# Will this change to a Trainium2 kernel pass its check?

The kernel runs 3 model parts in a row (w2v, aftf, olmo1) on the 8 cores of one Trainium2 chip. It is written with Tile and Bass and kept as a source tree under src/, which a build step joins into one file. The check builds it, runs it in the instruction-level simulator with the race detector on, and compares the outputs with a reference. The source before the change passes.

## The change

~~~diff
--- a/src/aftf/mix.py
+++ b/src/aftf/mix.py
@@ -10,13 +10,13 @@
     for k in range(8):
         step = nc.tensor.matmul(ps, lhsT=a[w][:, k, :], rhs=x[:, k], start=k == 0 and bias_row is None, stop=k == 7)
     return ps, s.pe.tick(step)
-def flip(K, s, bank, src, dst, ready):
-    nc, ps = K.nc, K.A.half(bank)
+def flip(K, s, ps, src, dst, ready):
+    nc = K.nc
     s.pe.wait(ready)
     for r in range(4):
         step = nc.tensor.transpose(ps[:, 128 * r : 128 * r + 128], src[:, 128 * r : 128 * r + 128], K.A["ident"][:, :])
     s.dve.wait(s.pe.tick(step))
-    return s.dve.tick(nc.vector.tensor_copy(dst[:, :, :], ps[:, 0:512].rearrange("p (r f) -> p r f", r=4)))
+    return s.dve.tick(nc.vector.tensor_copy(dst[:, :, :], ps.rearrange("p (r f) -> p r f", r=4)))
 def weigh(K, s, bank, src, ready):
     nc = K.nc
     s.pe.wait(ready)
@@ -37,15 +37,15 @@
         v, full = project(K, s, 1, "wv2")
         s.dve.wait(full, heavy)
         both = s.dve.tick(nc.vector.scalar_tensor_tensor(out=hvT[:, :], in0=v, scalar=vec[:, BV : BV + 1], in1=heT[:, :], op0=ALU.add, op1=ALU.mult))
-        he = flip(K, s, 4, heT, heN, heavy)
+        he = flip(K, s, a.half(3)[:, 0:512], heT, heN, heavy)
         q, full = project(K, s, 2, "wq2")
         s.act.wait(full)
         gate = s.act.tick(nc.scalar.activation(out=sig[:, :], in_=q, func=ACTF.Sigmoid, bias=vec[:, BQ : BQ + 1], scale=1.0))
-        hv = flip(K, s, 5, hvT, hvN, both)
-        s.dve.wait(weigh(K, s, 6, heN, he))
-        part = s.dve.tick(nc.vector.reciprocal(rden[:, :], a.bank(6)))
-        s.dve.wait(weigh(K, s, 7, hvN, hv), part)
-        part = s.dve.tick(nc.vector.tensor_tensor(out=rden[:, :], in0=rden[:, :], in1=a.bank(7), op=ALU.mult))
+        hv = flip(K, s, a.half(3)[:, 512:1024], hvT, hvN, both)
+        s.dve.wait(weigh(K, s, 4, heN, he))
+        part = s.dve.tick(nc.vector.reciprocal(rden[:, :], a.bank(4)))
+        s.dve.wait(weigh(K, s, 5, hvN, hv), part)
+        part = s.dve.tick(nc.vector.tensor_tensor(out=rden[:, :], in0=rden[:, :], in1=a.bank(5), op=ALU.mult))
         s.dve.wait(part, gate)
         dst = a["mix2_s"][:, :, :].rearrange("p s (h i) -> p h s i", h=2)
         for h in range(2):
@@ -53,6 +53,6 @@
             step = nc.vector.tensor_tensor(out=dst[:, h], in0=two(rden), in1=two(sig), op=ALU.mult)
         s.dve.tick(step)
         s.last(s.pe, a["x1_d"], a["wk2"], a["wv2"], a["wq2"], a["bkrow"], a["ones"], a["ident"], a["nearT"])
-        s.last(s.dve, heT, hvT, sig, heN, hvN, rden, a["mix2_s"], vec, m, *a.pair)
+        s.last(s.dve, heT, hvT, sig, heN, hvN, rden, a["mix2_s"], vec, m, *a.pair[0:3])
         s.last(s.act, heT, sig, vec, m, a.pair[1])
 
--- a/src/aftf/near.py
+++ b/src/aftf/near.py
@@ -13,7 +13,7 @@
             s.pool.wait(ready)
             masked.append(s.pool.tick(nc.gpsimd.affine_select(out=diag, in_=diag, pattern=[[-1, 128]], compare_op=ALU.is_ge, fill=0.0, base=0, channel_multiplier=1)))
         for r in range(4):
-            ps = a.half(6 + r % 2)
+            ps = a.half(4 + r % 2)
             s.pe.wait(*masked, *emptied[r - 2 : r - 1])
             for t in range(r, 4):
                 step = nc.tensor.transpose(ps[:, 128 * t : 128 * t + 128], pos[:, t, 128 * r : 128 * r + 128], a["ident"][:, :])
@@ -21,5 +21,5 @@
             emptied.append(s.dve.tick(nc.vector.tensor_copy(nearT[:, r, 128 * r : 512], ps[:, 128 * r : 512])))
         s.last(s.pe, pos, a["ident"])
         s.last(s.act, m)
-        s.last(s.dve, nearT, a.pair[3])
+        s.last(s.dve, nearT, a.pair[2])
 
--- a/src/common/mlp.py
+++ b/src/common/mlp.py
@@ -3,41 +3,56 @@
 def chunks(T):
     n = 8 if 8 * T <= 512 else 4
     return [(r, n) for r in range(0, 8, n)]
-def up(K, p, tiles=range(4)):
-    nc, a = K.nc, K.A
-    h, w, hid, T = a[p.hd], a[p.wup], a[p.hid], p.T
-    steps = [(j, r0, nr) for j in tiles for r0, nr in chunks(T)]
-    used = a.pair[0 : (min(len(steps), 4) + 1) // 2]
-    with section(K, "up_" + p.hid) as s:
-        gelus = []
-        for i, (j, r0, nr) in enumerate(steps):
-            ps = a.bank(i % 4)[:, 0 : nr * T]
-            s.pe.wait(*gelus[i - 4 : i - 3])
+class Banks:
+    def __init__(self, K, s):
+        self.K, self.s, self.i, self.emptied = K, s, 0, []
+    def take(self, n):
+        self.s.pe.wait(*self.emptied[-2:-1] if self.i > 1 else ())
+        self.i += 1
+        return self.K.A.bank(6 + (self.i - 1) % 2)[:, 0:n]
+    def give(self, mark):
+        self.emptied.append(mark)
+        return mark
+def up(K, s, p, banks, tiles):
+    nc, a, T = K.nc, K.A, p.T
+    h, w, hid = a[p.hd], a[p.wup], a[p.hid]
+    for j in tiles:
+        for r0, nr in chunks(T):
+            ps = banks.take(nr * T)
             for k in range(8):
                 cols = h[:, r0 : r0 + nr, T * k : T * k + T]
                 mm = nc.tensor.matmul(ps, lhsT=w[:, k, 128 * j : 128 * j + 128], rhs=cols, start=k == 0, stop=k == 7)
             s.act.wait(s.pe.tick(mm))
-            b = a[p.vec][:, p.bup + j : p.bup + j + 1]
-            gelus.append(s.act.tick(nc.scalar.activation(out=hid[:, j, r0 * T : r0 * T + nr * T], in_=ps, func=ACTF.Gelu_apprx_tanh, bias=b)))
-        s.last(s.pe, h, w)
-        s.last(s.act, hid, a[p.vec], *used)
-def down(K, p, tiles=range(8)):
-    nc, a = K.nc, K.A
-    w, hid, out, T = a[p.wdn], a[p.hid], a[p.ps], p.T
-    steps = [(j, r0, nr) for j in tiles for r0, nr in chunks(T)]
-    used = a.pair[2 : 2 + (min(len(steps), 4) + 1) // 2]
-    with section(K, "down_" + p.hid) as s:
-        emptied = []
-        for i, (j, r0, nr) in enumerate(steps):
-            ps = a.bank(4 + i % 4)[:, 0 : nr * T]
-            s.pe.wait(*emptied[i - 4 : i - 3])
+            b, out = a[p.vec][:, p.bup + j : p.bup + j + 1], hid[:, j, r0 * T : r0 * T + nr * T]
+            banks.give(s.act.tick(nc.scalar.activation(out=out, in_=ps, func=ACTF.Gelu_apprx_tanh, bias=b)))
+            yield
+def down(K, s, p, banks, tiles):
+    nc, a, T = K.nc, K.A, p.T
+    w, hid, out = a[p.wdn], a[p.hid], a[p.ps]
+    s.pe.wait(*banks.emptied[-1:])
+    for j in tiles:
+        for r0, nr in chunks(T):
+            ps = banks.take(nr * T)
             for k in range(4):
                 mm = nc.tensor.matmul(ps, lhsT=w[:, k, 128 * j : 128 * j + 128], rhs=hid[:, k, r0 * T : r0 * T + nr * T], start=k == 0, stop=k == 3)
-            e, copy = ((s.dve, nc.vector.tensor_copy), (s.act, nc.scalar.copy))[i % 2]
+            e, copy = ((s.dve, nc.vector.tensor_copy), (s.act, nc.scalar.copy))[banks.i % 2]
             e.wait(s.pe.tick(mm))
-            dst, src = out[:, r0 : r0 + nr, T * j : T * j + T], ps.rearrange("p (s t) -> p s t", t=T)
-            emptied.append(e.tick(copy(dst, src)))
-        s.last(s.pe, w, hid)
-        for e in (s.dve, s.act):
-            s.last(e, out, *used)
+            banks.give(e.tick(copy(out[:, r0 : r0 + nr, T * j : T * j + T], ps.rearrange("p (s t) -> p s t", t=T))))
+            yield
+def run(K, p, ups=(), downs=(), beside=None, loads=()):
+    a = K.A
+    with section(K, f"mlp_{p.hid}_{len(ups)}{len(downs)}") as s:
+        banks, other = Banks(K, s), beside and beside(K, s)
+        for n, steps in ((2, up(K, s, p, banks, ups)), (1, down(K, s, p, banks, downs))):
+            for i, _ in enumerate(steps):
+                if banks.i == 1:
+                    K.stream.put(K, s, loads, (s.pe, 1))
+                for _ in range(n if other else 0):
+                    other.step()
+        if other:
+            other.close()
+        s.last(s.pe, *([a[p.hd], a[p.wup]] if ups else []), *([a[p.wdn]] if downs else []), a[p.hid])
+        s.last(s.act, a[p.hid], *([a[p.vec]] if ups else []), a.pair[3], *([a[p.ps]] if downs else []))
+        if downs:
+            s.last(s.dve, a[p.ps], a.pair[3])
 
--- a/src/common/section.py
+++ b/src/common/section.py
@@ -16,7 +16,8 @@
                 self.engine.wait_ge(clock.sem, n)
 class Section:
     def __init__(self, nc, sems, done):
-        self.done, self.at_end = done, []
+        self.done, self.at_end, self.loads = done, [], {}
+        self.sp = Clock(nc.sync, None)
         self.clocks = [Clock(getattr(nc, e), s) for e, s in zip(ENGINES, sems)]
         self.pe, self.act, self.dve, self.pool = self.clocks
     def free(self, mark, *tensors):
--- a/src/common/stream.py
+++ b/src/common/stream.py
@@ -1,20 +1,23 @@
-from src.common.section import whole
+from src.common.section import section, whole
 RING = 4
 class Stream:
     def __init__(self, tc):
         self.ring = [tc.alloc_semaphore(f"load{i}") for i in range(RING)]
         self.turn = 0
+    def put(self, K, s, loads, *marks):
+        s.sp.wait(*marks)
+        for tensor, dst, src in loads:
+            sem = self.ring[self.turn % RING]
+            n = s.loads.get(sem.num, 0)
+            if self.turn >= RING:
+                K.nc.sync.wait_ge(sem, n)
+            s.loads[sem.num] = n + 16
+            K.nc.sync.dma_start(out=dst, in_=src).then_inc(sem, 16)
+            s.done.setdefault((sem, n + 16), []).append(whole(tensor))
+            self.turn += 1
     def issue(self, K, name, loads):
-        done, count = {}, [0] * RING
-        with K.tc.tile_critical(name="load_" + name, done=done):
-            for tensor, dst, src in loads:
-                i = self.turn % RING
-                if self.turn >= RING:
-                    K.nc.sync.wait_ge(self.ring[i], count[i])
-                count[i] += 16
-                K.nc.sync.dma_start(out=dst, in_=src).then_inc(self.ring[i], 16)
-                done.setdefault((self.ring[i], count[i]), []).append(whole(tensor))
-                self.turn += 1
+        with section(K, "load_" + name) as s:
+            self.put(K, s, loads)
 def folded(K, name, src, k=8):
     t = K.A[name]
     return t, whole(t), K.ins[src][:, :].rearrange("(p k) n -> p k n", k=k)
--- a/src/olmo1/plan.py
+++ b/src/olmo1/plan.py
@@ -3,8 +3,8 @@
 GATE_AT = (0, 46, 86, 70)
 DOWN_AT = (26, 34, 181, 143)
 PLAN = {
-    **{f"gate{i}": (GATE_AT[i] * KB, (128, 2, 8, 256), BF16, (6, 6, 12, 13)[i], 16) for i in range(4)},
-    **{f"upw{i}": (GATE_AT[i] * KB + 8 * KB, (128, 2, 8, 256), BF16, (6, 6, 12, 13)[i], 16) for i in range(4)},
+    **{f"gate{i}": (GATE_AT[i] * KB, (128, 2, 8, 256), BF16, (8, 9, 12, 13)[i], 16) for i in range(4)},
+    **{f"upw{i}": (GATE_AT[i] * KB + 8 * KB, (128, 2, 8, 256), BF16, (8, 9, 12, 13)[i], 16) for i in range(4)},
     **{f"dn{i}": (DOWN_AT[i] * KB, (128, 8, 2, 256), BF16, (15, 15, 14, 14)[i], 17) for i in range(4)},
     "z3_s": (67 * KB, (128, 16, 32), BF16, 15, 16),
     "z3_d": (135 * KB, (128, 8, 512), BF16, 15, 16),
--- a/src/schedule.py
+++ b/src/schedule.py
@@ -26,58 +26,52 @@
     load_(K, "first", load.first(K))
     load.vectors(K)
     consts.make(K)
-    load_(K, "second", load.second(K) + aftf_load.early(K))
-    load.biases(K)
-    aftf_load.vectors(K)
-    olmo1_load.vectors(K)
     with exchange.round_of(K, 8, "h0_d0", "h0_d1", "mixA_d", "mixB_d", "hA_d", "hB_d", "pA_d", "x1_d"):
+        w2v_enter.run(K, 0)
+        load.cast(K)
         for b in range(2):
-            w2v_enter.run(K, b)
             project.columns(K, w2v_enter.COLUMNS[b])
-            exchange.gather(K, a[f"h0_d{b}"][:, :, :], a[f"h0_s{b}"][:, :, :].rearrange("p k t -> p (k t)"))
+            gather_rows(K, f"h0_d{b}", f"h0_s{b}")
+            if b == 0:
+                w2v_enter.run(K, 1)
+        qkv.run(K, 0)
+        qkv.run(K, 1, load.second(K) + aftf_load.early(K))
+        load.biases(K)
         load.residual(K)
-        qkv.run(K, 0)
-        qkv.run(K, 1)
         attend.run(K, w2v.A, (0, 1))
-        exchange.scatter(K, a["mixA_d"][:, :, :], a["mixA_s"][:, :, :])
-        attend.run(K, w2v.B, (0,))
+        scatter(K, "mixA_d", "mixA_s")
+        aftf_load.vectors(K)
+        olmo1_load.vectors(K)
         aftf_load.biases(K)
         project.run(K, A)
         project.columns(K, A)
-        exchange.gather(K, a["hA_d"][:, :, :], a["hA_s"][:, :, :].rearrange("p k t -> p (k t)"))
-        attend.run(K, w2v.B, (1,))
-        exchange.scatter(K, a["mixB_d"][:, :, :], a["mixB_s"][:, :, :])
-        mlp.up(K, A)
-        load_(K, "olmo1_0", olmo1_load.gate_up(K, 0) + olmo1_load.gate_up(K, 1))
-        mlp.down(K, A)
-        exchange.scatter(K, a["pA_d"][:, :, :], a["pA_s"][:, :, :])
+        gather_rows(K, "hA_d", "hA_s")
+        mlp.run(K, A, range(4), range(8), beside=lambda K, s: attend.Attend(K, s, w2v.B, (0, 1)))
+        scatter(K, "pA_d", "pA_s")
+        scatter(K, "mixB_d", "mixB_s")
+        near.run(K)
         project.run(K, B)
+        finish.run(K, A)
+        load_(K, "aftf_late", aftf_load.late(K) + olmo1_load.gate_up(K, 0))
+        enter.run(K, a["yA"])
         project.columns(K, B)
-        exchange.gather(K, a["hB_d"][:, :, :], a["hB_s"][:, :, :].rearrange("p k t -> p (k t)"))
-        near.run(K)
-        load_(K, "aftf_late", aftf_load.late(K))
-        finish.run(K, A)
-        enter.run(K, a["yA"])
-        mlp.up(K, B, (0, 1))
+        gather_rows(K, "hB_d", "hB_s")
         project.columns(K, aftf_groups.ENTER)
-        exchange.gather(K, a["x1_d"][:, :, :], a["x1_s"][:, :, :].rearrange("p k t -> p (k t)"))
-    mlp.up(K, B, (2, 3))
+        gather_rows(K, "x1_d", "x1_s")
+    mlp.run(K, B, range(4), loads=olmo1_load.gate_up(K, 1))
     with exchange.round_of(K, 5, "y0_root", "mix2_d", "h2_d", "p2_d", "pB_d"):
+        mix.run(K)
+        scatter(K, "mix2_d", "mix2_s")
         stores.send_stripes(K, a["y0_root"], w2v.A.stripes, a["yA"])
-        mlp.down(K, B, (0, 1))
-        mix.run(K)
-        exchange.scatter(K, a["mix2_d"][:, :, :], a["mix2_s"][:, :, :])
-        mlp.down(K, B, (2, 3, 4))
+        mlp.run(K, B, downs=(0, 1, 2, 3, 4))
         project.run(K, C)
-        mlp.down(K, B, (5, 6))
+        mlp.run(K, B, downs=(5, 6))
         project.columns(K, C)
-        exchange.gather(K, a["h2_d"][:, :, :], a["h2_s"][:, :, :].rearrange("p k t -> p (k t)"))
-        mlp.down(K, B, (7,))
-        exchange.scatter(K, a["pB_d"][:, :, :], a["pB_s"][:, :, :])
-        load_(K, "olmo1_2", olmo1_load.gate_up(K, 2) + olmo1_load.gate_up(K, 3))
-        mlp.up(K, C)
-        mlp.down(K, C)
-        exchange.scatter(K, a["p2_d"][:, :, :], a["p2_s"][:, :, :])
+        gather_rows(K, "h2_d", "h2_s")
+        mlp.run(K, B, downs=(7,))
+        scatter(K, "pB_d", "pB_s")
+        mlp.run(K, C, range(4), range(8), loads=olmo1_load.gate_up(K, 2) + olmo1_load.gate_up(K, 3))
+        scatter(K, "p2_d", "p2_s")
     with exchange.round_of(K, 3, "y0_root", "y1_root", "z3_d"):
         finish.run(K, B)
         load_(K, "olmo1_4", olmo1_load.down(K, 0) + olmo1_load.down(K, 1) + olmo1_load.down(K, 2) + olmo1_load.down(K, 3))
@@ -89,7 +83,7 @@
         stores.send_stripes(K, a["y1_root"], ((0, 1), (256, 1)), a["y2"])
     down.selector(K)
     with exchange.round_of(K, 6, "res3", "hid3_d0", "hid3_d1", "hid3_d2", "hid3_d3", "y2_root"):
-        exchange.scatter(K, a["res3"][:, :, :], a["y2c"][:, :, :])
+        scatter(K, "res3", "y2c")
         for q in range(4):
             gateup.quarter(K, q)
             exchange.gather(K, a[f"hid3_d{q}"][:, :, :], a[f"hid3_s{q}"][:, :, :].rearrange("p j t -> p (j t)"))
@@ -98,4 +92,8 @@
         down.run(K)
         stores.send_columns(K, a["y2_root"], a["y3"])
     stores.store(K, 2, a["y2_root"])
+def gather_rows(K, dst, src):
+    exchange.gather(K, K.A[dst][:, :, :], K.A[src][:, :, :].rearrange("p k t -> p (k t)"))
+def scatter(K, dst, src):
+    exchange.scatter(K, K.A[dst][:, :, :], K.A[src][:, :, :])
 
--- a/src/w2v/attend.py
+++ b/src/w2v/attend.py
@@ -10,25 +10,32 @@
         stop = min(end, (q // 256 + 1) * 256)
         yield q - g.spans[b][0], q // 256, q % 256 // 32, (stop - q) // 32
         q = stop
-def run(K, g, blocks):
-    a, todo = K.A, [u for b in blocks for u in units(g, b)]
-    n = len(todo)
-    ends = {sum(u[0] <= b for u in todo): b for b in blocks}
-    with section(K, f"attend{g.name}{blocks[0]}") as s:
-        exps, scaled, flipped, copied = [], [], [], []
-        for i in range(n + 5):
-            if i < n:
-                exps.append(weigh(K, s, g, todo[i], i, exps[i - 2 : i - 1], flipped[i - 4 : i - 3]))
-            if 0 <= i - 1 < n:
-                scaled.append(scale(K, s, i - 1, exps[i - 1]))
-            if 0 <= i - 3 < n:
-                flipped.append(flip(K, s, i - 3, scaled[i - 3], copied[i - 5 : i - 4]))
-            if 0 <= i - 4 < n:
-                copied.append(copy(K, s, todo[i - 4], i - 4, flipped[i - 4]))
-            if i - 4 in ends:
-                mix(K, s, g, ends[i - 4], copied[i - 6 : i - 4])
+class Attend:
+    def __init__(self, K, s, g, blocks):
+        self.K, self.s, self.g, self.blocks, self.i = K, s, g, blocks, 0
+        self.todo = [u for b in blocks for u in units(g, b)]
+        self.ends = {sum(u[0] <= b for u in self.todo): b for b in blocks}
+        self.exps, self.scaled, self.flipped, self.copied, self.mixed = [], [], [], [], []
+    def step(self):
+        K, s, g, i, n, copied = self.K, self.s, self.g, self.i, len(self.todo), self.copied
+        if i < n:
+            self.exps.append(weigh(K, s, g, self.todo[i], i, self.exps[i - 2 : i - 1], self.flipped[i - 4 : i - 3]))
+        if 0 <= i - 1 < n:
+            self.scaled.append(scale(K, s, i - 1, self.exps[i - 1]))
+        if 0 <= i - 4 < n:
+            copied.append(copy(K, s, self.todo[i - 4], i - 4, self.flipped[i - 4]))
+        if 0 <= i - 3 < n:
+            self.flipped.append(flip(K, s, i - 3, self.scaled[i - 3], copied[-1:]))
+        if i - 4 in self.ends:
+            self.mixed.append(mix(K, s, g, self.ends[i - 4], copied[i - 6 : i - 4], self.mixed[-1:]))
+        self.i += 1
+        return self.i < n + 5
+    def close(self):
+        while self.step():
+            pass
+        s, g, a, blocks = self.s, self.g, self.K.A, self.blocks
         s.last(s.pe, a["q" + g.name], a["kT"], a["v"], a["ident"], *(a[f"p{i}"] for i in range(4)), *(a[f"pT{2 * b + e}"] for b in blocks for e in range(2)))
-        s.last(s.dve, a[f"mix{g.name}_s"], a["att1"], a.pair[2], a.pair[3])
+        s.last(s.dve, a[f"mix{g.name}_s"], a["att1"], a.pair[2])
         s.last(s.act, a.pair[0], a.pair[1], a.pair[2])
 def weigh(K, s, g, unit, i, pair_free, p_free):
     nc, a = K.nc, K.A
@@ -52,7 +59,7 @@
     s.dve.wait(s.dve.tick(nc.vector.reciprocal(st[:, 2:3], st[:, 1:2])))
     return s.dve.tick(nc.vector.tensor_scalar(out=p[:, :], in0=p[:, :], scalar1=st[:, 2:3], scalar2=None, op0=ALU.mult))
 def flip(K, s, i, ready, bank_free):
-    nc, p, ps = K.nc, K.A[f"p{i % 4}"], K.A.half(4 + i % 2)
+    nc, p, ps = K.nc, K.A[f"p{i % 4}"], K.A.half(4)
     s.pe.wait(ready, *bank_free)
     for r in range(5):
         step = nc.tensor.transpose(ps[:, 128 * r : 128 * r + 128], p[:, 128 * r : 128 * r + 128], K.A["ident"][:, :])
@@ -60,17 +67,17 @@
 def copy(K, s, unit, i, ready):
     nc, a = K.nc, K.A
     b, e, _, c = unit
-    cols = a.half(4 + i % 2)[:, 0:640].rearrange("p (r t) -> p r t", r=5)
+    cols = a.half(4)[:, 0:640].rearrange("p (r t) -> p r t", r=5)
     clock, put = (s.dve, nc.vector.tensor_copy) if i % 4 == 3 else (s.act, nc.scalar.copy)
     clock.wait(ready)
     if e is None:
         put(a[f"pT{2 * b}"][:, :, c : c + 64], cols[:, :, 0:64])
         return clock.tick(put(a[f"pT{2 * b + 1}"][:, :, c : c + 64], cols[:, :, 64:128]))
     return clock.tick(put(a[f"pT{2 * b + e}"][:, :, c : c + 128], cols))
-def mix(K, s, g, b, ready):
+def mix(K, s, g, b, ready, bank_free):
     nc, a, n = K.nc, K.A, g.spans[b][1]
-    out = a.pair[3][:, b, 0:n]
-    s.pe.wait(*ready)
+    out = a.bank(5)[:, 0:n]
+    s.pe.wait(*ready, *bank_free)
     for r in range(5):
         for e in range(2):
             rows = slice(64 * e, 64 * e + 64)
@@ -80,5 +87,8 @@
         dst = a[f"mix{g.name}_s"][:, s0 : s0 + ns, 32 * h : 32 * h + 32]
         src = out[:, c : c + 32 * ns].rearrange("p (s i) -> p s i", i=32)
         step = nc.vector.tensor_copy(dst, src)
-    s.dve.tick(step)
+    return s.dve.tick(step)
+def run(K, g, blocks):
+    with section(K, f"attend{g.name}{blocks[0]}") as s:
+        Attend(K, s, g, blocks).close()
 
--- a/src/w2v/groups.py
+++ b/src/w2v/groups.py
@@ -7,5 +7,5 @@
         T=g.mine, mix=f"mix{n}_d", w="wo1", x="x" + n, z="zg", h=f"h{n}_s", scratch="stg1", row="AB".index(n), vec="vec1", gain=GM, bias=BM, eps=EPS,
         after="bd1", bank=bank, hd=f"h{n}_d", wup="wup1", hid="hid" + n, bup=BUP, wdn="wdn1", ps=f"p{n}_s", pd=f"p{n}_d", y="y" + n, all=f"y{n}_all",
     )
-GROUP = {"A": names(A, 0), "B": names(B, 4)}
+GROUP = {"A": names(A, 0), "B": names(B, 0)}
 
--- a/src/w2v/load.py
+++ b/src/w2v/load.py
@@ -22,7 +22,8 @@
     for name, c, n in (("g_a", GA, 8), ("b_a", BA, 8), ("b_q", BQ, 1), ("b_k", BK, 1), ("b_v", BV, 1), ("g_m", GM, 8), ("b_m", BM, 8)):
         nc.scalar.dma_start(out=s[:, c : c + n], in_=i["w2v_" + name][:].rearrange("(p k) -> p k", k=n))
     nc.scalar.dma_start(out=s[:, BUP : BUP + 4], in_=i["w2v_b_up"][:].rearrange("(j p) -> p j", p=128), allow_slow_non_contiguous=True)
-    nc.gpsimd.tensor_copy(K.A["vec1"][:, 0:39], s[:, 0:39])
+def cast(K):
+    K.nc.gpsimd.tensor_copy(K.A["vec1"][:, 0:39], K.A["vec1_b"][:, 0:39])
 def biases(K):
     nc, i, a = K.nc, K.ins, K.A
     nc.scalar.dma_start(out=a["bo1"][:, :], in_=i["w2v_b_o"][:].unsqueeze(0).broadcast_to([96, 1024]))
--- a/src/w2v/plan.py
+++ b/src/w2v/plan.py
@@ -8,15 +8,15 @@
     "wk1": (123 * KB, (128, 8, 128), BF16, 0, 1),
     "wv1": (125 * KB, (128, 8, 128), BF16, 0, 1),
     "vT": (190 * KB, (128, 640), BF16, 1, 1),
-    "qA": (46 * KB, (128, 512), BF16, 1, 5),
-    "qB": (47 * KB, (128, 768), BF16, 1, 5),
-    "kT": (48 * KB + 512, (128, 1280), BF16, 1, 5),
-    "v": (51 * KB, (128, 10, 128), BF16, 1, 5),
-    "p0": (54 * KB, (128, 640), BF16, 2, 5),
-    "p1": (54 * KB + 1280, (128, 640), BF16, 2, 5),
-    "p2": (54 * KB + 2560, (128, 640), BF16, 2, 5),
-    "p3": (54 * KB + 3840, (128, 640), BF16, 2, 5),
-    **{f"pT{i}": ((164, 181)[i // 2] * KB + 4480 * (i % 2), (128, 5, 448), BF16, 2, 5) for i in range(4)},
+    "qA": (46 * KB, (128, 512), BF16, 1, 6),
+    "qB": (47 * KB, (128, 768), BF16, 1, 6),
+    "kT": (48 * KB + 512, (128, 1280), BF16, 1, 6),
+    "v": (51 * KB, (128, 10, 128), BF16, 1, 6),
+    "p0": (54 * KB, (128, 640), BF16, 2, 6),
+    "p1": (54 * KB + 1280, (128, 640), BF16, 2, 6),
+    "p2": (54 * KB + 2560, (128, 640), BF16, 2, 6),
+    "p3": (54 * KB + 3840, (128, 640), BF16, 2, 6),
+    **{f"pT{i}": ((0, 181)[i // 2] * KB + 4480 * (i % 2), (128, 5, 448), BF16, 2, 6) for i in range(4)},
     "wo1": (70 * KB, (128, 8, 1024), BF16, 0, 7),
     "wup1": (86 * KB, (128, 8, 512), BF16, 0, 9),
     "wdn1": (94 * KB, (128, 4, 1024), BF16, 0, 11),
@@ -46,7 +46,7 @@
     "bd1": (68 * KB, (96, 1024), BF16, 0, 13),
     "st1": (62 * KB + 512, (128, 2, 16), F32, 0, 1),
     "stg1": (197 * KB + 768, (128, 2, 16), F32, 4, 13),
-    "att1": (63 * KB, (128, 20, 4), F32, 2, 5),
+    "att1": (63 * KB, (128, 20, 4), F32, 2, 6),
     "zg": (64 * KB, (96, 1024), BF16, 4, 7),
 }
 
--- a/src/w2v/qkv.py
+++ b/src/w2v/qkv.py
@@ -4,11 +4,12 @@
 from src.w2v.load import BK, BQ, BV
 def parts(h, k):
     return h[:, :, 80 * k : 80 * k + 64], h[:, :, 80 * k + 64 : 80 * k + 80]
-def run(K, b):
+def run(K, b, loads=()):
     nc, a = K.nc, K.A
     h, vec, kT, v = a[f"h0_d{b}"], a["vec1"], a["kT"], a["v"]
     with section(K, f"qkv{b}") as s:
         vT = biased(K, s, a["vT"], 0, a.pair[0], BV, s.pe.tick(columns(K, a.pair[0], "wv1", h)))
+        K.stream.put(K, s, loads, vT)
         biased(K, s, kT, BLOCK * b, a.pair[1], BK, s.pe.tick(columns(K, a.pair[1], "wk1", h)))
         queries(K, s, b, s.pe.tick(columns(K, a.pair[2], "wq1", h)))
         s.pe.wait(vT)
~~~

## Review

Nothing has been printed yet beyond the diff, which moves PSUM banks (half, bank, pair), shifts SBUF offsets and lifetimes in the plans, and adds Stream.put with counts per section. This look starts from the names half, bank and pair in the hunks: where are they defined, and which other lines of src/ use them?

~~~text
$ grep -rnE 'def half|def bank|\.pair\b|\.half\(|\.bank\(|class Arena|def step|def round_of|def section|def whole|PLAN' src
src/olmo1/down.py:13:        out = [a.bank(4 + 2 * i)[:, 0:256] for i in range(2)]
src/olmo1/down.py:26:        s.last(s.dve, y, a.pair[2], a.pair[3])
src/olmo1/gateup.py:9:            ps, sg = a.pair[(2 * q + j) % 4], a[f"sg{j}"]
src/olmo1/gateup.py:20:            s.free(done, a.pair[(2 * q + j) % 4], sg)
src/olmo1/plan.py:5:PLAN = {
src/olmo1/enter.py:16:    z, z3, vec, ps = a["zg2"], a["z3_s"], a["vec3"], a.half(2)
src/olmo1/enter.py:31:        s.free((s.dve, 1), z3, a.pair[1])
src/schedule.py:16:PLAN = {**consts.PLAN, **w2v_plan.PLAN, **aftf_plan.PLAN, **olmo1_plan.PLAN}
src/schedule.py:20:        K = Kernel(tc, ins, outs, arena.Arena(nc, slab, PLAN))
src/common/section.py:3:def whole(t):
src/common/section.py:33:def section(K, name):
src/common/arena.py:15:class Arena:
src/common/arena.py:22:        self.pair = [nc.alloc_psum_tensor(f"pair{i}", [128, 2, 512], F32) for i in range(PAIRS)]
src/common/arena.py:25:    def bank(self, i):
src/common/arena.py:26:        return self.pair[i // 2][:, i % 2, :]
src/common/arena.py:27:    def half(self, i):
src/common/arena.py:28:        return self.pair[i // 2][:, i % 2, :].bitcast(BF16)
src/common/mlp.py:10:    used = a.pair[0 : (min(len(steps), 4) + 1) // 2]
src/common/mlp.py:14:            ps = a.bank(i % 4)[:, 0 : nr * T]
src/common/mlp.py:28:    used = a.pair[2 : 2 + (min(len(steps), 4) + 1) // 2]
src/common/mlp.py:32:            ps = a.bank(4 + i % 4)[:, 0 : nr * T]
src/common/project.py:10:            ps, cols = a.bank(p.bank + half), slice(512 * half, 512 * half + 512)
src/common/project.py:22:        s.last(s.dve, z, a.pair[p.bank // 2])
src/common/project.py:26:    z, h, vec, ps = a[p.z], a[p.h], a[p.vec], a.half(p.bank + 2)
src/common/project.py:37:        s.last(s.dve, h, vec, a.pair[p.bank // 2 + 1])
src/common/consts.py:3:PLAN = {
src/common/finish.py:8:            ps, cols = a.bank(p.bank + half), slice(512 * half, 512 * half + 512)
src/common/finish.py:16:        s.last(s.dve, x, y, a.pair[p.bank // 2])
src/common/exchange.py:7:def round_of(K, transfers, *filled):
src/aftf/mix.py:7:    ps = a.bank(bank)
src/aftf/mix.py:14:    nc, ps = K.nc, K.A.half(bank)
src/aftf/mix.py:25:        step = nc.tensor.matmul(K.A.bank(bank)[:, cols], lhsT=src[:, r, :], rhs=K.A["nearT"][:, r, cols], start=r == 0, stop=r == 3, skip_group_check=True)
src/aftf/mix.py:46:        part = s.dve.tick(nc.vector.reciprocal(rden[:, :], a.bank(6)))
src/aftf/mix.py:48:        part = s.dve.tick(nc.vector.tensor_tensor(out=rden[:, :], in0=rden[:, :], in1=a.bank(7), op=ALU.mult))
src/aftf/mix.py:56:        s.last(s.dve, heT, hvT, sig, heN, hvN, rden, a["mix2_s"], vec, m, *a.pair)
src/aftf/mix.py:57:        s.last(s.act, heT, sig, vec, m, a.pair[1])
src/aftf/near.py:16:            ps = a.half(6 + r % 2)
src/aftf/near.py:24:        s.last(s.dve, nearT, a.pair[3])
src/aftf/plan.py:3:PLAN = {
src/w2v/plan.py:3:PLAN = {
(53 lines in all)
~~~

The grep placed pair, bank and half at src/common/arena.py:22-28: half(i) and bank(i) are one bank of pair i // 2. It printed section() at src/common/section.py:33, whose Section the diff extends with loads and an sp Clock. How do wait, tick, last and free work there?

~~~text
$ cat -n src/common/section.py | sed -n '1,60p'
1	from contextlib import contextmanager
2	ENGINES = ("tensor", "scalar", "vector", "gpsimd")
3	def whole(t):
4	    return t[tuple(slice(None) for _ in t.shape)]
5	class Clock:
6	    def __init__(self, engine, sem):
7	        self.engine, self.sem, self.n, self.seen = engine, sem, 0, {}
8	    def tick(self, step):
9	        step.then_inc(self.sem, 1)
10	        self.n += 1
11	        return self, self.n
12	    def wait(self, *marks):
13	        for clock, n in marks:
14	            if self.seen.get(clock, 0) < n:
15	                self.seen[clock] = n
16	                self.engine.wait_ge(clock.sem, n)
17	class Section:
18	    def __init__(self, nc, sems, done):
19	        self.done, self.at_end = done, []
20	        self.clocks = [Clock(getattr(nc, e), s) for e, s in zip(ENGINES, sems)]
21	        self.pe, self.act, self.dve, self.pool = self.clocks
22	    def free(self, mark, *tensors):
23	        self.done.setdefault((mark[0].sem, mark[1]), []).extend(map(whole, tensors))
24	    def last(self, clock, *tensors):
25	        self.at_end.append((clock, tensors))
26	    def close(self):
27	        for clock, tensors in self.at_end:
28	            self.free((clock, clock.n), *tensors)
29	        for c in self.clocks:
30	            if c.n:
31	                self.done.setdefault((c.sem, c.n), [])
32	@contextmanager
33	def section(K, name):
34	    done = {}
35	    with K.nc.named_scope(name), K.tc.tile_critical(name=name, done=done):
36	        s = Section(K.nc, K.sems, done)
37	        yield s
38	        s.close()
~~~

section.py showed that wait drops an already seen mark, that done maps a semaphore and count to freed tensors, and that lines 33-38 share K.sems over all sections through tile_critical. The plan hunks change offsets and lifetime pairs. In src/common/arena.py, printed by the first grep, how are placement and the two last numbers used, and is overlap of live tiles checked?

~~~text
$ cat -n src/common/arena.py | sed -n '1,60p'
1	from src.common.types import BF16, F32
2	SIZE = 205 * 1024
3	PAIRS = 4
4	def width(shape, dtype):
5	    n = 4 if dtype == F32 else 2
6	    for d in shape[1:]:
7	        n *= d
8	    return n
9	def check(plan):
10	    rows = [(o, o + width(s, t), a, b, n) for n, (o, s, t, a, b) in plan.items()]
11	    for i, (lo, hi, a, b, n) in enumerate(rows):
12	        assert hi <= SIZE and lo % 32 == 0, f"{n} ends at {hi}"
13	        for lo2, hi2, a2, b2, n2 in rows[:i]:
14	            assert hi <= lo2 or hi2 <= lo or b < a2 or b2 < a, f"{n} and {n2} share bytes in stages {max(a, a2)}..{min(b, b2)}"
15	class Arena:
16	    def __init__(self, nc, slab, plan):
17	        check(plan)
18	        base = nc.lookup_mloc(slab).addr
19	        self.t = {n: nc.alloc_sbuf_tensor_at(n, list(s), t, offset=base + o) for n, (o, s, t, _, _) in plan.items()}
20	        for name, shape in (("y0_root", [1280, 1024]), ("y1_root", [512, 1024]), ("y2_root", [256, 2048])):
21	            self.t[name] = nc.dram_tensor(name, shape, BF16)
22	        self.pair = [nc.alloc_psum_tensor(f"pair{i}", [128, 2, 512], F32) for i in range(PAIRS)]
23	    def __getitem__(self, name):
24	        return self.t[name]
25	    def bank(self, i):
26	        return self.pair[i // 2][:, i % 2, :]
27	    def half(self, i):
28	        return self.pair[i // 2][:, i % 2, :].bitcast(BF16)
~~~

arena.py:9-14 refuses byte overlap only where the stage pairs meet, and lines 19 and 22 fix SBUF by offset and PSUM by pair, so the stage numbers are labels that a true order must match. The diff moves pT0 from 164 KB to byte 0 and pT1 from 164 KB + 4480 to byte 4480, and stretches several ends from 5 to 6. Which w2v tensors lie near those bytes, and in which stages?

~~~text
$ cat -n src/w2v/plan.py | sed -n '1,54p'
1	from src.common.types import BF16, F32
2	KB = 1024
3	PLAN = {
4	    **{f"xe{b}": ((155 + 2 * b) * KB, (80, 1024), BF16, 0, 0) for b in range(2)},
5	    **{f"h0_s{b}": (159 * KB + 1280 * b, (128, 8, 80), BF16, 0, 1) for b in range(2)},
6	    **{f"h0_d{b}": (10 * KB * b, (128, 8, 640), BF16, 0, 1) for b in range(2)},
7	    "wq1": (121 * KB, (128, 8, 128), BF16, 0, 1),
8	    "wk1": (123 * KB, (128, 8, 128), BF16, 0, 1),
9	    "wv1": (125 * KB, (128, 8, 128), BF16, 0, 1),
10	    "vT": (190 * KB, (128, 640), BF16, 1, 1),
11	    "qA": (46 * KB, (128, 512), BF16, 1, 5),
12	    "qB": (47 * KB, (128, 768), BF16, 1, 5),
13	    "kT": (48 * KB + 512, (128, 1280), BF16, 1, 5),
14	    "v": (51 * KB, (128, 10, 128), BF16, 1, 5),
15	    "p0": (54 * KB, (128, 640), BF16, 2, 5),
16	    "p1": (54 * KB + 1280, (128, 640), BF16, 2, 5),
17	    "p2": (54 * KB + 2560, (128, 640), BF16, 2, 5),
18	    "p3": (54 * KB + 3840, (128, 640), BF16, 2, 5),
19	    **{f"pT{i}": ((164, 181)[i // 2] * KB + 4480 * (i % 2), (128, 5, 448), BF16, 2, 5) for i in range(4)},
20	    "wo1": (70 * KB, (128, 8, 1024), BF16, 0, 7),
21	    "wup1": (86 * KB, (128, 8, 512), BF16, 0, 9),
22	    "wdn1": (94 * KB, (128, 4, 1024), BF16, 0, 11),
23	    "xA": (102 * KB, (64, 1024), F32, 0, 8),
24	    "xB": (106 * KB, (96, 1024), F32, 0, 13),
25	    "xAb": (110 * KB, (64, 1024), BF16, 0, 1),
26	    "xBb": (112 * KB, (96, 1024), BF16, 0, 1),
27	    "mixA_s": (114 * KB, (128, 8, 64), BF16, 2, 4),
28	    "mixA_d": (115 * KB, (128, 8, 64), BF16, 0, 4),
29	    "mixB_s": (116 * KB, (128, 8, 96), BF16, 3, 7),
30	    "mixB_d": (117 * KB + 512, (128, 8, 96), BF16, 0, 7),
31	    "hA_s": (121 * KB, (128, 8, 64), BF16, 4, 6),
32	    "hB_s": (122 * KB, (128, 8, 96), BF16, 7, 9),
33	    "hA_d": (127 * KB, (128, 8, 512), BF16, 0, 6),
34	    "hB_d": (143 * KB, (128, 8, 768), BF16, 0, 9),
35	    "hidA": (155 * KB, (128, 4, 512), BF16, 6, 6),
36	    "hidB": (159 * KB, (128, 4, 768), BF16, 9, 11),
37	    "pA_s": (165 * KB, (128, 8, 512), BF16, 6, 8),
38	    "pA_d": (173 * KB, (128, 8, 512), BF16, 0, 8),
39	    "pB_s": (181 * KB, (128, 8, 768), BF16, 11, 13),
40	    "pB_d": (143 * KB, (128, 8, 768), BF16, 11, 13),
41	    "yA": (193 * KB, (64, 1024), BF16, 8, 10),
42	    "yB": (195 * KB, (96, 1024), BF16, 13, 14),
43	    "vec1_b": (199 * KB, (128, 40), BF16, 0, 0),
44	    "vec1": (197 * KB, (128, 40), F32, 0, 13),
45	    "bo1": (66 * KB, (96, 1024), BF16, 0, 1),
46	    "bd1": (68 * KB, (96, 1024), BF16, 0, 13),
47	    "st1": (62 * KB + 512, (128, 2, 16), F32, 0, 1),
48	    "stg1": (197 * KB + 768, (128, 2, 16), F32, 4, 13),
49	    "att1": (63 * KB, (128, 20, 4), F32, 2, 5),
50	    "zg": (64 * KB, (96, 1024), BF16, 4, 7),
51	}
~~~

w2v/plan.py closed pT0 on the w2v side: h0_d0 at byte 0 ends in stage 1, pT0 and pT1 live in 2..6, and gate0, first in GATE_AT, starts at 8. The schedule hunk now runs near.run before project.run(B), and finish and enter between project.run(B) and project.columns(B). Do the aftf tiles, placed in src/aftf/plan.py, share bytes with zg, wo1, hB_s or mixB_d in that new order?

~~~text
$ cat -n src/aftf/plan.py | sed -n '1,60p'
1	from src.common.types import BF16, F32
2	KB = 1024
3	PLAN = {
4	    "pos": (42 * KB, (128, 4, 512), BF16, 0, 9),
5	    "nearT": (16 * KB, (128, 4, 512), BF16, 6, 10),
6	    "wq2": (22 * KB, (128, 8, 128), BF16, 0, 10),
7	    "wk2": (24 * KB, (128, 8, 128), BF16, 0, 10),
8	    "wv2": (20 * KB, (128, 8, 128), BF16, 0, 10),
9	    "wup2": (26 * KB, (128, 8, 512), BF16, 0, 14),
10	    "wdn2": (34 * KB, (128, 4, 1024), BF16, 0, 14),
11	    "wo2": (70 * KB, (128, 8, 1024), BF16, 8, 12),
12	    "x1_s": (123 * KB + 512, (128, 8, 64), BF16, 8, 10),
13	    "x1_d": (135 * KB, (128, 8, 512), BF16, 0, 10),
14	    "heT": (62 * KB, (128, 512), BF16, 10, 10),
15	    "hvT": (63 * KB, (128, 512), BF16, 10, 10),
16	    "sig": (64 * KB, (128, 512), BF16, 10, 10),
17	    "heN": (65 * KB, (128, 4, 128), BF16, 10, 10),
18	    "hvN": (66 * KB, (128, 4, 128), BF16, 10, 10),
19	    "rden": (114 * KB, (128, 512), F32, 10, 10),
20	    "mix2_s": (119 * KB, (128, 8, 64), BF16, 10, 12),
21	    "mix2_d": (120 * KB, (128, 8, 64), BF16, 10, 12),
22	    "xC": (110 * KB, (64, 1024), F32, 8, 15),
23	    "zg2": (116 * KB, (64, 1024), BF16, 8, 15),
24	    "h2_s": (124 * KB + 512, (128, 8, 64), BF16, 12, 14),
25	    "h2_d": (127 * KB, (128, 8, 512), BF16, 12, 14),
26	    "hid2": (155 * KB, (128, 4, 512), BF16, 14, 14),
27	    "p2_s": (165 * KB, (128, 8, 512), BF16, 14, 15),
28	    "p2_d": (173 * KB, (128, 8, 512), BF16, 14, 15),
29	    "y2": (193 * KB, (64, 1024), BF16, 15, 17),
30	    "bo2": (199 * KB, (64, 1024), BF16, 5, 8),
31	    "bd2": (201 * KB, (64, 1024), BF16, 5, 15),
32	    "vec2": (197 * KB + 160, (128, 40), F32, 0, 15),
33	    "vec2_b": (198 * KB, (128, 40), BF16, 0, 5),
34	    "stg2": (197 * KB + 512, (128, 3, 16), F32, 4, 15),
35	    "negmax": (198 * KB + 512, (128, 8), F32, 5, 10),
36	    "bkrow": (198 * KB + 128, (1, 128), BF16, 0, 10),
37	}
~~~

aftf/plan.py shows wo2 over wo1 at 70 KB from stage 8, zg2 at 116 KB over mixB_s and mixB_d from 8, and nearT at 16 KB, clear of pT0. The diff adds waits that no tick follows: nc.sync in put with empty loads, and PE in down() with no tiles. What do the docs say of tile_critical, done, and when its semaphores are cleared?

~~~text
$ grep -rnE 'tile_critical|critical' docs
(library or docs, not printed)
~~~

The grep named docs/trainium-docs/programming-models/02-tile.md and gave its section on critical sections from line 118 on, with done from about line 140; the clearing rule itself was not in those lines. What does that section require of waits and increments of the section's own semaphores?

~~~text
$ cat -n docs/trainium-docs/programming-models/02-tile.md | sed -n '116,182p'
(library or docs, not printed)
~~~

For sections with done, 02-tile.md:157 answers the part on waits: the count of a listed semaphore runs on while the context is open, and Tile raises the body's own waits on it by the value that stood at entry. The diff now runs both B blocks in one Attend with a running i. In src/w2v/attend.py, does i fit att1's 20 rows, and which engines touch p, pT, att1 and the pairs?

~~~text
$ cat -n src/w2v/attend.py | sed -n '1,80p'
1	from src.common.section import section
2	from src.common.types import ACTF, ALU, AX
3	from src.w2v.config import BLOCK
4	def units(g, b):
5	    q0, n = g.spans[b]
6	    return [(b, e, q0 + 128 * i, 128 * i) for i in range(n // 128) for e in range(2)] + [(b, None, q0 + n - 64, n - 64)]
7	def pieces(g, b):
8	    q, end = g.spans[b][0], sum(g.spans[b])
9	    while q < end:
10	        stop = min(end, (q // 256 + 1) * 256)
11	        yield q - g.spans[b][0], q // 256, q % 256 // 32, (stop - q) // 32
12	        q = stop
13	def run(K, g, blocks):
14	    a, todo = K.A, [u for b in blocks for u in units(g, b)]
15	    n = len(todo)
16	    ends = {sum(u[0] <= b for u in todo): b for b in blocks}
17	    with section(K, f"attend{g.name}{blocks[0]}") as s:
18	        exps, scaled, flipped, copied = [], [], [], []
19	        for i in range(n + 5):
20	            if i < n:
21	                exps.append(weigh(K, s, g, todo[i], i, exps[i - 2 : i - 1], flipped[i - 4 : i - 3]))
22	            if 0 <= i - 1 < n:
23	                scaled.append(scale(K, s, i - 1, exps[i - 1]))
24	            if 0 <= i - 3 < n:
25	                flipped.append(flip(K, s, i - 3, scaled[i - 3], copied[i - 5 : i - 4]))
26	            if 0 <= i - 4 < n:
27	                copied.append(copy(K, s, todo[i - 4], i - 4, flipped[i - 4]))
28	            if i - 4 in ends:
29	                mix(K, s, g, ends[i - 4], copied[i - 6 : i - 4])
30	        s.last(s.pe, a["q" + g.name], a["kT"], a["v"], a["ident"], *(a[f"p{i}"] for i in range(4)), *(a[f"pT{2 * b + e}"] for b in blocks for e in range(2)))
31	        s.last(s.dve, a[f"mix{g.name}_s"], a["att1"], a.pair[2], a.pair[3])
32	        s.last(s.act, a.pair[0], a.pair[1], a.pair[2])
33	def weigh(K, s, g, unit, i, pair_free, p_free):
34	    nc, a = K.nc, K.A
35	    b, e, q0, _ = unit
36	    q, kT, ps, p, st = a["q" + g.name], a["kT"], a.pair[i % 2], a[f"p{i % 4}"], a["att1"][:, i, :]
37	    s.pe.wait(*pair_free)
38	    for half in range(2):
39	        c = BLOCK * b + 320 * half
40	        for e1 in (0, 1) if e is None else (e,):
41	            rows = slice(64 * e1, 64 * e1 + 64)
42	            out, cols = (ps[rows, half, 0:320], slice(q0, q0 + 64)) if e is None else (ps[:, half, 0:320], slice(q0, q0 + 128))
43	            step = nc.tensor.matmul(out, lhsT=q[rows, cols], rhs=kT[rows, c : c + 320], start=True, stop=True)
44	    s.dve.wait(s.pe.tick(step))
45	    top = s.dve.tick(nc.vector.tensor_reduce(out=st[:, 0:1], in_=ps[:, :, 0:320], axis=AX.XY, op=ALU.max, negate=True))
46	    s.act.wait(top, *p_free)
47	    out = p[:, :].rearrange("p (h c) -> p h c", h=2)
48	    return s.act.tick(nc.scalar.activation(out=out, in_=ps[:, :, 0:320], func=ACTF.Exp, bias=st[:, 0:1], scale=1.0, accum_out=st[:, 1:2]))
49	def scale(K, s, i, ready):
50	    nc, p, st = K.nc, K.A[f"p{i % 4}"], K.A["att1"][:, i, :]
51	    s.dve.wait(ready)
52	    s.dve.wait(s.dve.tick(nc.vector.reciprocal(st[:, 2:3], st[:, 1:2])))
53	    return s.dve.tick(nc.vector.tensor_scalar(out=p[:, :], in0=p[:, :], scalar1=st[:, 2:3], scalar2=None, op0=ALU.mult))
54	def flip(K, s, i, ready, bank_free):
55	    nc, p, ps = K.nc, K.A[f"p{i % 4}"], K.A.half(4 + i % 2)
56	    s.pe.wait(ready, *bank_free)
57	    for r in range(5):
58	        step = nc.tensor.transpose(ps[:, 128 * r : 128 * r + 128], p[:, 128 * r : 128 * r + 128], K.A["ident"][:, :])
59	    return s.pe.tick(step)
60	def copy(K, s, unit, i, ready):
61	    nc, a = K.nc, K.A
62	    b, e, _, c = unit
63	    cols = a.half(4 + i % 2)[:, 0:640].rearrange("p (r t) -> p r t", r=5)
64	    clock, put = (s.dve, nc.vector.tensor_copy) if i % 4 == 3 else (s.act, nc.scalar.copy)
65	    clock.wait(ready)
66	    if e is None:
67	        put(a[f"pT{2 * b}"][:, :, c : c + 64], cols[:, :, 0:64])
68	        return clock.tick(put(a[f"pT{2 * b + 1}"][:, :, c : c + 64], cols[:, :, 64:128]))
69	    return clock.tick(put(a[f"pT{2 * b + e}"][:, :, c : c + 128], cols))
70	def mix(K, s, g, b, ready):
71	    nc, a, n = K.nc, K.A, g.spans[b][1]
72	    out = a.pair[3][:, b, 0:n]
73	    s.pe.wait(*ready)
74	    for r in range(5):
75	        for e in range(2):
76	            rows = slice(64 * e, 64 * e + 64)
77	            step = nc.tensor.matmul(out[rows, :], lhsT=a["v"][:, 5 * b + r, rows], rhs=a[f"pT{2 * b + e}"][:, r, 0:n], start=r == 0, stop=r == 4)
78	    s.dve.wait(s.pe.tick(step))
79	    for c, h, s0, ns in pieces(g, b):
80	        dst = a[f"mix{g.name}_s"][:, s0 : s0 + ns, 32 * h : 32 * h + 32]
~~~

attend.py:6 gives two units (e = 0 and 1) for each full 128 columns of a block plus one for its last 64 columns, and pT's 448 columns cap a block at 3*2+1 = 7 units, so two blocks stay under 20 rows; PE waits, reused p and half(4) follow earlier ticks. load.second now starts inside qkv(1) and cast after enter. In src/w2v/load.py, which tensors do first, second, vectors, biases and residual fill or read?

~~~text
$ cat -n src/w2v/load.py | sed -n '1,50p'
1	from concourse import bass
2	from src.common.stream import blocked, folded
3	from src.common.types import ALU
4	from src.w2v.config import A, B, rows
5	GA, BA, BQ, BK, BV, GM, BM, BUP = 0, 8, 16, 17, 18, 19, 27, 35
6	def first(K):
7	    x, out = K.ins["w2v_x"], []
8	    for b in range(2):
9	        t = K.A[f"xe{b}"]
10	        out.append((t, t[0:64, :], x[bass.ds(K.rank * 64 + 640 * b, 64), :]))
11	        out.append((t, t[64:80, :], x[bass.ds(K.rank * 16 + 640 * b + 512, 16), :]))
12	    return out + [folded(K, f"w{n}1", "w2v_w_" + n) for n in "kqv"]
13	def second(K):
14	    rest = []
15	    for g in (A, B):
16	        t = K.A[f"x{g.name}b"]
17	        for h, (start, step) in enumerate(g.stripes):
18	            rest.append((t, t[32 * h : 32 * h + 32, :], rows(K.ins["w2v_x"], start, step, K.rank * 32, 32)))
19	    return rest + [blocked(K, "wo1", "w2v_w_o"), folded(K, "wup1", "w2v_w_up"), blocked(K, "wdn1", "w2v_w_down")]
20	def vectors(K):
21	    nc, i, s = K.nc, K.ins, K.A["vec1_b"]
22	    for name, c, n in (("g_a", GA, 8), ("b_a", BA, 8), ("b_q", BQ, 1), ("b_k", BK, 1), ("b_v", BV, 1), ("g_m", GM, 8), ("b_m", BM, 8)):
23	        nc.scalar.dma_start(out=s[:, c : c + n], in_=i["w2v_" + name][:].rearrange("(p k) -> p k", k=n))
24	    nc.scalar.dma_start(out=s[:, BUP : BUP + 4], in_=i["w2v_b_up"][:].rearrange("(j p) -> p j", p=128), allow_slow_non_contiguous=True)
25	    nc.gpsimd.tensor_copy(K.A["vec1"][:, 0:39], s[:, 0:39])
26	def biases(K):
27	    nc, i, a = K.nc, K.ins, K.A
28	    nc.scalar.dma_start(out=a["bo1"][:, :], in_=i["w2v_b_o"][:].unsqueeze(0).broadcast_to([96, 1024]))
29	    nc.scalar.dma_start(out=a["bd1"][:, :], in_=i["w2v_b_down"][:].unsqueeze(0).broadcast_to([96, 1024]))
30	def residual(K):
31	    for g in (A, B):
32	        x = K.A["x" + g.name]
33	        K.nc.gpsimd.tensor_tensor(out=x[:, :], in0=K.A[f"x{g.name}b"][:, :], in1=K.A["bo1"][0 : g.mine, :], op=ALU.add)
~~~

second fills xAb, xBb, wo1, wup1 and wdn1 only; in the printed schedule hunk xAb and xBb are first used in load.residual, wo1 in project.run(A), wup1 and wdn1 in mlp.run for A; first keeps wk1, wq1 and wv1. The hunk also reorders transfers: scatter pA before mixB, and gather hB after finish. In src/common/exchange.py, printed at line 7 by the first grep, does round_of tie a transfer's semaphore or permission to its position?

~~~text
$ cat -n src/common/exchange.py | sed -n '1,60p'
1	from contextlib import contextmanager
2	from concourse import mybir
3	from concourse.replica_groups import get_cc_xor_peer_info
4	from src.common.section import whole
5	from src.common.types import CORES, GROUPS
6	@contextmanager
7	def round_of(K, transfers, *filled):
8	    outs = [whole(K.A[n]) for n in filled]
9	    with K.tc.collective(replica_groups=GROUPS, shared_outs=outs, sems=transfers) as cc:
10	        K.round = (cc, iter(cc.sems))
11	        yield
12	        assert next(K.round[1], None) is None, "the round has transfers left"
13	def send(K, dst, src, **how):
14	    cc, sems = K.round
15	    arrived = next(sems)
16	    with K.nc.named_scope("send_" + src.tensor.name):
17	        inc = cc.remote_dma_broadcast_einops(dst, src, remote_sem=arrived, **how)
18	        cc.wait_inc(arrived, inc, acquire=[dst])
19	def gather(K, dst, src):
20	    send(K, dst, src, repeat="R p c -> S p R c")
21	def scatter(K, dst, src):
22	    send(K, dst, src, rearrange="R p S c -> S p R c")
23	def to_root(K, dst, parts):
24	    cc, sems = K.round
25	    arrived = next(sems)
26	    for place, src in parts(0):
27	        K.nc.gpsimd.dma_start(out=place, in_=src)
28	    for arm in K.tc.SwitchCoreId([mybir.EngineType.Pool], n=128):
29	        rank = arm.logical % CORES
30	        if rank:
31	            peer = get_cc_xor_peer_info(arm.logical, rank)
32	            for place, src in parts(rank):
33	                cc.remote_dma(place, src, remote_sem=arrived, pid=peer.peer_pid, routing_id=peer.peer_routing_id, dma_engine_mask=peer.peer_dma_mask)
34	        else:
35	            masks = [get_cc_xor_peer_info(arm.logical + r, r).peer_dma_mask for r in range(1, CORES)]
36	            cc.wait_entry_barrier(synchronizes=[whole(dst)])
37	            cc.wait_inc(arrived, len(parts(0)) * sum(m.bit_count() for m in masks), acquire=[whole(dst)])
~~~

exchange.py:9-15 gives each send the next semaphore of its round; the hunk still has eight sends in the first round and five in the second. In the mix hunk, hv's transposes may write half(3)[:, 512:1024] while DVE copies half(3)[:, 0:512]. Do the docs or rules forbid PE writes beside another engine's read in one PSUM bank?

~~~text
$ grep -rnE '([Ss]ame|one|a) (PSUM )?bank.*(read|writ|fatal|collision|transpose|concurren|zero)|bank (collision|conflict)|while .* (reads|writes) .*bank' docs
(library or docs, not printed)
~~~

The grep pointed to docs/trainium-docs/memories/02-psum.md:183-189 and 02-tile.md:303: a PE write and a DVE read at the same time in one bank and one 32-partition quadrant collide, and between the instructions of a critical section's body Tile adds no waits (02-tile.md:118). In mix, hv's transposes wait for both, ticked before he's copy. Does the section at 183 say that the simulator or race detector counts such a pair at bank level, though the bytes differ?

~~~text
$ cat -n docs/trainium-docs/memories/02-psum.md | sed -n '181,222p'
(library or docs, not printed)
~~~

The page answered yes: 02-psum.md:206 says that the simulator's race detector flags unordered accesses of two engines to one bank and quadrant even on different bytes. Mix's hv transposes on PE and he's copy on DVE fit that, since the latest DVE mark that PE waits for before them is both, ticked earlier than the copy. Among the parts not read: lines 1-6, 8-9 and 26-36 of mix.py, w2v_enter, and the release of a sent source. Does the check report a data race in mix?

## Verdict

1. The change moves PSUM banks, merges attend B into mlp A and reorders loads and transfers. In mix, both flips now write one bank: half(3)[:, 0:512] and half(3)[:, 512:1024] (arena.py:27-28).
2. Before, he used half(4) and hv half(5), so the banks differed.
3. Now he's copy on DVE reads bank 3, while hv's transposes on PE write it. PE's wait is `both`, ticked on DVE before that copy. PE waits for `he` only in weigh, after hv's transposes. The q project between takes no mark; its first lines were not read. Tile adds no waits between the instructions of a critical body (02-tile.md:118), and the detector counts by bank and quadrant (02-psum.md:206). This likely fires and weighs most.
4. Closed: pT0 and pT1 at byte 0 (w2v/plan.py:6, 19; gate0 starts at 8); wo2 loads after project.run(B) in the hunk; att1 rows (attend.py:6); half(4) reuse, since flip waits copied[-1:]; Banks.take waits for the bank's previous mark, down for the last gelu; a listed semaphore is counted on until the context closes (02-tile.md:157); eight and five sends match the rounds (exchange.py:9-15).
5. Open: zg2 overwrites mixB_s, a sent source, at 116 KB, its release unread; and whether w2v_enter reads vec1 before cast. Both weigh less than step 3.

Forecast: data race.

## The check

~~~text
tile_stack_w2v_aftf_olmo1.py: 35 modules, 1009 lines
E   concourse.bass_interp.WorkerRaceCondition: Worker process crashed during simulation: 2 (exit code 1), 3 (exit code 1), 4 (exit code 1), 5 (exit code 1), 6 (exit code 1), 7 (exit code 1), 8 (exit code 1)
E   Worker 2 raised bass_rust.PsumBankConflict: PSUM bank conflict (core 1): PE WRITE(pair1) and the earlier DVE READ(pair1) both use PSUM bank 3, partitions 0-31, and nothing orders them: the earlier instruction is DVE instruction #163 and engine PE is only synchronized with DVE instructions through #162. Two engines may not access one 2048-byte PSUM bank within the same 32-partition quadrant at the same time, reads included and whether or not their bytes overlap (here partitions 0-127 on DVE and 0-127 on PE): the bank is one single-ported RAM per partition and the hardware does not arbitrate. On trn2 the NEFF runs to completion and NRT reports TRAINIUM_NC_ERROR_TYPE_PSUM_COLLISION (NRT_EXEC_COMPLETED_WITH_ERR, code 1004), a colliding read can return corrupted data and a colliding Activation or DVE write is mostly dropped; measured for every pairing of a PE write, an Activation read or write and a DVE read or write in one block, clean across quadrants and across banks. Order the two with a semaphore wait, or put them on different banks. (neuron-cc's scheduler fences such pairs, in a
E   Prior Instruction I-1547 : DVE TensorCopy wait:S[steps_tensor]>=78 out=[dt.bfloat16@timed_kernel/heN_164_set:[[512, 128], [1, 512]]] in=[dt.bfloat16@pair1_set+1024:[[2048, 128], [1, 512]]]  update:S[steps_vector]++1 layer=timed_kernel/mix
E   Current Instruction I-1559 :  PE Matmult wait:S[steps_vector]>=113 out=[dt.bfloat16@pair1_set+1536:[[2048, 128], [1, 128]]] in=[dt.bfloat16@timed_kernel/ident_94_set:[[128, 128], [1, 128]], dt.bfloat16@timed_kernel/hvT_162_set:[[512, 128], [1, 128]]] start_tensor_calc=True stop_tensor_calc=True is_transpose=True tile_size=(128, 128) tile_position=(0, 0)  layer=timed_kernel/mix
E   Prior READ AP: PhysicalAccessPattern(ap=[[2048, 128], [1, 512]], offset=1024, dtype=dt.bfloat16, dynamic_ap_info=None, memref='pair1', memsetref='pair1_set', shape_register=None, bass_ap=None)
E   Current WRITE AP: PhysicalAccessPattern(ap=[[2048, 128], [1, 128]], offset=1536, dtype=dt.bfloat16, dynamic_ap_info=None, memref='pair1', memsetref='pair1_set', shape_register=None, bass_ap=None)
E   Prior Instruction Traceback:
E     File "test_sim_stack_w2v_aftf_olmo1.py", line 1161, in test_tile_stack_w2v_aftf_olmo1
E       _rtest()
E     File "test_sim_stack_w2v_aftf_olmo1.py", line 867, in test_tile_stack_w2v_aftf_olmo1
E       _ret = tile_stack_w2v_aftf_olmo1_kernel(tc, ins, outs)
E     File "src/main.py:6, in tile_stack_w2v_aftf_olmo1_kernel
E       schedule__run(tc, ins, outs)
E     File "src/schedule.py:22, in schedule__run
E       schedule__stages(K)
E     File "src/schedule.py:63, in schedule__stages
E       aftf_mix__run(K)
E     File "src/aftf/mix.py:40, in aftf_mix__run
E       he = aftf_mix__flip(K, s, a.half(3)[:, 0:512], heT, heN, heavy)
E     File "src/aftf/mix.py:19, in aftf_mix__flip
E       return s.dve.tick(nc.vector.tensor_copy(dst[:, :, :], ps.rearrange("p (r f) -> p r f", r=4)))
E   Current Instruction Traceback:
E     File "test_sim_stack_w2v_aftf_olmo1.py", line 1161, in test_tile_stack_w2v_aftf_olmo1
E       _rtest()
E     File "test_sim_stack_w2v_aftf_olmo1.py", line 867, in test_tile_stack_w2v_aftf_olmo1
E       _ret = tile_stack_w2v_aftf_olmo1_kernel(tc, ins, outs)
E     File "src/main.py:6, in tile_stack_w2v_aftf_olmo1_kernel
E       schedule__run(tc, ins, outs)
E     File "src/schedule.py:22, in schedule__run
E       schedule__stages(K)
E     File "src/schedule.py:63, in schedule__stages
E       aftf_mix__run(K)
E     File "src/aftf/mix.py:44, in aftf_mix__run
E       hv = aftf_mix__flip(K, s, a.half(3)[:, 512:1024], hvT, hvN, both)
E     File "src/aftf/mix.py:17, in aftf_mix__flip
E       step = nc.tensor.transpose(ps[:, 128 * r : 128 * r + 128], src[:, 128 * r : 128 * r + 128], K.A["ident"][:, :])
E   (The other workers' errors are in this exception's `raised`, and on stderr.)
1 failed
~~~

## Finding the cause

The check answered that the race fires: DVE #163, he's copy at mix.py:40 and 19, reads bank 3, while PE's transposes at mix.py:44 know DVE only through #162. This look reads the changed src/aftf/mix.py in full: which exact line passes the mark both, and would the mark he cover it?

~~~text
$ cat -n src/aftf/mix.py | sed -n '1,58p'
1	from src.aftf.config import BQ, BV
2	from src.common.section import section
3	from src.common.types import ACTF, ALU, AX
4	def project(K, s, bank, w, bias_row=None):
5	    nc, a = K.nc, K.A
6	    x = a["x1_d"][:, :, :].rearrange("p r (k h i) -> p k h r i", k=8, h=2)
7	    ps = a.bank(bank)
8	    if bias_row is not None:
9	        nc.tensor.matmul(ps, lhsT=bias_row, rhs=a["ones"][:, :], start=True, stop=False)
10	    for k in range(8):
11	        step = nc.tensor.matmul(ps, lhsT=a[w][:, k, :], rhs=x[:, k], start=k == 0 and bias_row is None, stop=k == 7)
12	    return ps, s.pe.tick(step)
13	def flip(K, s, ps, src, dst, ready):
14	    nc = K.nc
15	    s.pe.wait(ready)
16	    for r in range(4):
17	        step = nc.tensor.transpose(ps[:, 128 * r : 128 * r + 128], src[:, 128 * r : 128 * r + 128], K.A["ident"][:, :])
18	    s.dve.wait(s.pe.tick(step))
19	    return s.dve.tick(nc.vector.tensor_copy(dst[:, :, :], ps.rearrange("p (r f) -> p r f", r=4)))
20	def weigh(K, s, bank, src, ready):
21	    nc = K.nc
22	    s.pe.wait(ready)
23	    for r in range(4):
24	        cols = slice(128 * r, 512)
25	        step = nc.tensor.matmul(K.A.bank(bank)[:, cols], lhsT=src[:, r, :], rhs=K.A["nearT"][:, r, cols], start=r == 0, stop=r == 3, skip_group_check=True)
26	    return s.pe.tick(step)
27	def run(K):
28	    nc, a = K.nc, K.A
29	    vec, m = a["vec2"], a["negmax"]
30	    heT, hvT, sig, heN, hvN, rden = (a[n] for n in ("heT", "hvT", "sig", "heN", "hvN", "rden"))
31	    with section(K, "mix") as s:
32	        k, full = project(K, s, 0, "wk2", a["bkrow"][:, :])
33	        s.dve.wait(full)
34	        top = s.dve.tick(nc.vector.tensor_reduce(out=m[:, 4:5], in_=k, axis=AX.X, op=ALU.max, negate=True))
35	        s.act.wait(top)
36	        heavy = s.act.tick(nc.scalar.activation(out=heT[:, :], in_=k, func=ACTF.Exp, bias=m[:, 4:5], scale=1.0))
37	        v, full = project(K, s, 1, "wv2")
38	        s.dve.wait(full, heavy)
39	        both = s.dve.tick(nc.vector.scalar_tensor_tensor(out=hvT[:, :], in0=v, scalar=vec[:, BV : BV + 1], in1=heT[:, :], op0=ALU.add, op1=ALU.mult))
40	        he = flip(K, s, a.half(3)[:, 0:512], heT, heN, heavy)
41	        q, full = project(K, s, 2, "wq2")
42	        s.act.wait(full)
43	        gate = s.act.tick(nc.scalar.activation(out=sig[:, :], in_=q, func=ACTF.Sigmoid, bias=vec[:, BQ : BQ + 1], scale=1.0))
44	        hv = flip(K, s, a.half(3)[:, 512:1024], hvT, hvN, both)
45	        s.dve.wait(weigh(K, s, 4, heN, he))
46	        part = s.dve.tick(nc.vector.reciprocal(rden[:, :], a.bank(4)))
47	        s.dve.wait(weigh(K, s, 5, hvN, hv), part)
48	        part = s.dve.tick(nc.vector.tensor_tensor(out=rden[:, :], in0=rden[:, :], in1=a.bank(5), op=ALU.mult))
49	        s.dve.wait(part, gate)
50	        dst = a["mix2_s"][:, :, :].rearrange("p s (h i) -> p h s i", h=2)
51	        for h in range(2):
52	            two = lambda t: t[:, 256 * h : 256 * h + 256].rearrange("p (s i) -> p s i", i=32)
53	            step = nc.vector.tensor_tensor(out=dst[:, h], in0=two(rden), in1=two(sig), op=ALU.mult)
54	        s.dve.tick(step)
55	        s.last(s.pe, a["x1_d"], a["wk2"], a["wv2"], a["wq2"], a["bkrow"], a["ones"], a["ident"], a["nearT"])
56	        s.last(s.dve, heT, hvT, sig, heN, hvN, rden, a["mix2_s"], vec, m, *a.pair[0:3])
57	        s.last(s.act, heT, sig, vec, m, a.pair[1])
~~~

mix.py:44 passes both, the DVE mark of line 39, while he of line 40 is the DVE mark of the copy itself, one tick later on the same in-order engine, so it covers hvT's write too. The patch passes he there. Does the check then pass, or does another hazard of the change appear behind mix?

The message names PsumBankConflict on bank 3 of pair1: DVE TensorCopy of heN, DVE #163 (src/aftf/mix.py:40, through line 19), against PE's transpose of hvT (line 44, through line 17), with PE synchronized with DVE only through #162. The change moved both flips from banks 4 and 5 into the two halves of bank 3. The flip at line 44 waits for both, the tick of line 39, which DVE makes just before the copy of line 40. PE waits for that copy's tick, he, only in weigh at line 45, behind the transposes. PE may therefore write bank 3 while DVE still reads it; the detector counts by bank and quadrant, so the disjoint columns do not help.

~~~diff
--- a/src/aftf/mix.py
+++ b/src/aftf/mix.py
@@ -41,7 +41,7 @@
         q, full = project(K, s, 2, "wq2")
         s.act.wait(full)
         gate = s.act.tick(nc.scalar.activation(out=sig[:, :], in_=q, func=ACTF.Sigmoid, bias=vec[:, BQ : BQ + 1], scale=1.0))
-        hv = flip(K, s, a.half(3)[:, 512:1024], hvT, hvN, both)
+        hv = flip(K, s, a.half(3)[:, 512:1024], hvT, hvN, he)
         s.dve.wait(weigh(K, s, 4, heN, he))
         part = s.dve.tick(nc.vector.reciprocal(rden[:, :], a.bank(4)))
         s.dve.wait(weigh(K, s, 5, hvN, hv), part)
~~~

PE now waits for he before it writes the second half of bank 3, and he comes after both on DVE, so hvT is also complete. The conflict at mix.py:44 should vanish. The code after mix has not been seen to run, but the check likely passes with matching outputs.

~~~text
tile_stack_w2v_aftf_olmo1.py: 35 modules, 1009 lines
Relative error of output 0 in the simulator: 3.563e-03
Relative error of output 1 in the simulator: 4.766e-03
Relative error of output 2 in the simulator: 5.773e-03
1 passed
~~~

## Why

In src/aftf/mix.py the change puts both flips into bank 3 of pair1, in disjoint column halves. The flip at line 44 waited for both, the DVE tick of line 39, while the DVE copy of line 40, which reads the first half, ticks one later. So nothing ordered PE's transposes of hvT behind that copy. The check raised PsumBankConflict: the copy was DVE #163, and PE was synchronized with DVE only through #162. Replacing both with he, the tick of that copy, was the single edit, and the check then passed, which isolates the missing wait. Carry away: in mix, the two flips held in separate banks with the second waiting for both, failed in one bank with that same wait although their columns were disjoint, and held in one bank with the second waiting for he.

Read before the verdict: src/common/section.py:1-60, src/common/arena.py:1-60, src/w2v/plan.py:1-54, src/aftf/plan.py:1-60, docs/trainium-docs/programming-models/02-tile.md:116-182, src/w2v/attend.py:1-80, src/w2v/load.py:1-50, src/common/exchange.py:1-60, docs/trainium-docs/memories/02-psum.md:181-222.
